# Will this change to a Trainium2 kernel pass its check?

The kernel runs 3 model parts in a row (vith, minicpm2, bitnet) on the 8 cores of one Trainium2 chip. It is written with Tile and Bass and kept as a source tree under src/, which a build step joins into one file. The check builds it, runs it in the instruction-level simulator with the race detector on, and compares the outputs with a reference. The source before the change passes.

## The change

~~~diff
--- a/src/bitnet/config.py
+++ b/src/bitnet/config.py
@@ -4,14 +4,14 @@
 HEADS = KV * GROUP
 QC, KC = D // 8, KV * E // 8
 QKV = QC + 2 * KC
+HALF, COLS = 64, (128, 128, 64)
 HIDDEN, HC, TILES = 3456, 432, 4
 PAIRS = MINE * KV
 SCALE = 0.088388348
-X1 = 1536
+X1, AGAIN = 1536, 1024
 SHARDS = {
     **{f"bitnet_w_{n}": (None, EIGHT) for n in ("q", "k", "v", "o", "gate", "up", "down")},
     "bitnet_k_past": (EIGHT, None, None, None), "bitnet_v_past": (EIGHT, None, None, None),
 }
-PACKED = [("bitnet_g_a", D), ("bitnet_g_m", D)]
-COLUMNS = [("bitnet_cos", 64, 64), ("bitnet_sin", 64, 64)]
+COLUMNS = [("bitnet_cos", 64, 64), ("bitnet_sin", 64, 64), ("bitnet_g_a", D, 128)]
 
--- a/src/bitnet/mlp.py
+++ b/src/bitnet/mlp.py
@@ -5,26 +5,31 @@
 from src.common.weave_cost import SOON, pe
 def up(k):
     k.stream.need("b.wg", "b.wu")
-    nc, hT = k.nc, k.kept["b.h2T"]
+    nc, (main, halves) = k.nc, k.kept["b.h2g"]
+    tiles = [main[:, r, BATCH * m : BATCH * m + BATCH] for r in range(8) for m in range(2)] + [halves[:, BATCH * (2 * i + 1) : BATCH * (2 * i + 2)] for i in range(4)]
     gate, upper = k.bank(FAST, [128, TILES, BATCH]), k.bank(FAST, [128, TILES, BATCH])
+    t, hidT = k.sbuf("b.gated", [128, TILES, BATCH], F32), k.sbuf("b.hidT", [128, TILES, BATCH])
+    parts = ((slice(0, 128), slice(0, TILES - 1)), (slice(0, HC % 128), slice(TILES - 1, TILES)))
     for ps, w in ((gate, k.kept["b.wg"]), (upper, k.kept["b.wu"])):
         for m in range(TILES):
             lo, hi = 128 * m, min(HC, 128 * m + 128)
             for f in range(KT):
-                nc.tensor.matmul(ps[: hi - lo, m, :], w[:, f, lo:hi], hT[:, f, :], start=f == 0, stop=f == KT - 1)
+                nc.tensor.matmul(ps[: hi - lo, m, :], w[:, f, lo:hi], tiles[f], start=f == 0, stop=f == KT - 1)
+        if ps is gate:
+            for part in parts:
+                r = k.kept["b.r2"][part[0], :].unsqueeze(1).to_broadcast([part[0].stop, part[1].stop - part[1].start, BATCH])
+                nc.vector.scalar_tensor_tensor(out=t[part], in0=gate[part], scalar=0.0, in1=r, op0=ALU.max, op1=ALU.mult)
+                nc.scalar.activation(out=t[part], in_=t[part], func=ACT.Square)
+                nc.vector.tensor_tensor(out=t[part], in0=t[part], in1=r, op=ALU.mult)
         yield pe(TILES * KT, BATCH)
-    r, t, hidT = k.sbuf("b.relu", [128, TILES, BATCH], F32), k.sbuf("b.gated", [128, TILES, BATCH], F32), k.sbuf("b.hidT", [128, TILES, BATCH])
-    for rows, tiles in ((slice(0, 128), slice(0, TILES - 1)), (slice(0, HC % 128), slice(TILES - 1, TILES))):
-        part = rows, tiles
-        nc.scalar.activation(out=r[part], in_=gate[part], func=ACT.Relu)
-        nc.vector.tensor_tensor(out=t[part], in0=r[part], in1=upper[part], op=ALU.mult)
-        nc.vector.tensor_tensor(out=hidT[part], in0=t[part], in1=r[part], op=ALU.mult)
+    for part in parts:
+        nc.vector.tensor_tensor(out=hidT[part], in0=t[part], in1=upper[part], op=ALU.mult)
     [hidg] = k.traffic.receive("f", [[128, 8, TILES * BATCH]])
     k.kept["b.hidg"] = hidg
     x, full = k.traffic.piece([hidg[:, :, : (TILES - 1) * BATCH], hidg[: HC % 128, :, (TILES - 1) * BATCH :]]), (TILES - 1) * BATCH
     x.gather(hidg[:, :, :full], hidT[:, : TILES - 1, :].rearrange("p m t -> p (m t)"), "R p c -> S p R c")
     x.gather(hidg[: HC % 128, :, full:], hidT[: HC % 128, TILES - 1, :], "R p c -> S p R c")
-    x.arrive(first=True)
+    x.arrive()
 def down(k):
     k.stream.need("b.wd")
     nc, hidg, w = k.nc, k.kept["b.hidg"], k.kept["b.wd"]
--- a/src/bitnet/norm.py
+++ b/src/bitnet/norm.py
@@ -1,26 +1,63 @@
 import concourse.bass as bass
 from src.bitnet import rows
-from src.bitnet.config import BATCH, D, KT, QC, X1
-from src.common import down, owner
-from src.common.group import FAST
+from src.bitnet.config import AGAIN, BATCH, COLS, D, HALF, KT, QC, X1
+from src.common import down, owner, transpose
+from src.common.group import FAST, place
+from src.common.kit import ALU, F32
 from src.common.weave import Wait
-from src.common.weave_cost import LANDED
+from src.common.weave_cost import LANDED, pe
 from src.minicpm2.config import CFG as MINICPM
+OWN = X1 // 128
+def _tile(x, f):
+    e, c = divmod(128 * f, X1 // 8)
+    n = min(128, X1 // 8 - c)
+    at = [X1 // 8 * place(e) + c] + [X1 // 8 * place(e + 1)] * (n < 128)
+    return [x[:, a : a + n] for a in at]
 def run(k):
-    nc, got, x = k.nc, k.traffic.slots["x"], k.sbuf("b.x", [128, D])
+    got = k.traffic.slots["x"]
     yield from down.sum_shares(k, MINICPM, FAST, k.kept["m.x1f"])
     k.traffic.receive("f", [])
     e = k.traffic.piece([got[:, :X1]])
     owner.gather_rows(e, got[:, :X1], k.kept["m.yf"][:, 0, :])
     e.arrive()
     yield Wait(LANDED)
+    x, gain = got[:BATCH, :X1], k.cols["bitnet_g_a"]
+    hT = k.kept["b.h1T"] = k.sbuf("b.h1T", [128, KT, BATCH])
+    rows.turn(k, [_tile(x, f) for f in range(8)], gain, hT, [(0, "dve"), (OWN, "dve")])
+    yield pe(8, BATCH)
+    rows.turn(k, [_tile(x, f) for f in range(8, OWN)], gain, hT, [(8, "act")])
+    yield pe(4, BATCH)
+def root(k):
+    x = k.traffic.slots["x"][:BATCH, :X1]
+    by, e = x.rearrange("t (j l c) -> t j l c", j=4, l=2), X1 // 8
+    rest = AGAIN - 5 * e
+    twice = [(by[:, :, 0, :], 2.0), (x[:, e : 2 * e], 2.0), (x[:, 3 * e : 3 * e + rest], 1.0)]
+    k.kept["b.r1"] = rows.root(k, ("b.ss", "b.j"), [by[:, 1:, 1, :]], twice)
+    yield 0.0
+def residual(k):
+    nc, x, got = k.nc, k.sbuf("b.x", [128, D]), k.traffic.slots["x"]
     to, from_ = owner.eighths(x[:BATCH, :X1], False), owner.eighths(got[:BATCH, :X1], True)
     nc.vector.tensor_copy(out=to[:, :, 0, :], in_=from_[:, :, 0, :])
     nc.scalar.copy(out=to[:, :, 1, :], in_=from_[:, :, 1, :])
-    nc.vector.tensor_copy(out=x[:BATCH, X1:], in_=x[:BATCH, : D - X1])
-    hT = k.kept["b.h1T"] = k.sbuf("b.h1T", [128, KT, BATCH])
-    yield from rows.turned_norm(k, ("b.ss", "b.hn"), x[:BATCH, :], k.packed["bitnet_g_a"], hT)
-    xres = k.kept["b.xres"] = k.sbuf("b.xres", [128, QC])
+    nc.vector.tensor_copy(out=x[:BATCH, X1:], in_=x[:BATCH, :AGAIN])
+    xres = k.sbuf("b.xres", [128, QC])
     pid = nc.scalar.partition_id()
     nc.scalar.dma_start(out=xres[:BATCH, :], in_=x[:BATCH, bass.ds(pid * QC, QC)])
+    yield 0.0
+    xT, xg, gain = k.sbuf("b.xT", [128, len(COLS), BATCH]), k.sbuf("b.xg", [128, len(COLS), BATCH]), k.kept["b.gain"]
+    ps = transpose.blocks(k, FAST, [xres[:BATCH, 128 * c : 128 * c + n] for c, n in enumerate(COLS)], rows=BATCH)
+    for c, n in enumerate(COLS):
+        nc.vector.tensor_copy(out=xT[:n, c, :], in_=ps[:n, c, :])
+        nc.vector.tensor_scalar(out=xg[:n, c, :], in0=ps[:n, c, :], scalar1=gain[:n, c : c + 1], scalar2=None, op0=ALU.mult)
+    k.kept.update({"b.xT": xT, "b.xg": xg})
+    yield 0.0
+def load_gain(k):
+    nc = k.nc
+    raw, out = k.sbuf("c.gain16", [128, len(COLS)]), k.sbuf("c.gain", [128, len(COLS)], F32)
+    mine = k.ins["bitnet_g_m"][:].rearrange("(r f) -> r f", r=8)[bass.ds(nc.gpsimd.partition_id(), 1), :].squeeze(0)
+    nc.gpsimd.memset(raw[:], 0.0)
+    nc.gpsimd.dma_start(out=raw[:, 0:2], in_=mine[: 2 * 128].rearrange("(m p) -> p m", p=128))
+    nc.gpsimd.dma_start(out=raw[:HALF, 2:3], in_=mine[2 * 128 :].rearrange("(m p) -> p m", p=HALF))
+    nc.gpsimd.tensor_copy(out=out[:], in_=raw[:])
+    k.kept["b.gain"] = out
 
--- a/src/bitnet/oproj.py
+++ b/src/bitnet/oproj.py
@@ -1,31 +1,51 @@
-from src.bitnet import rows
-from src.bitnet.config import BATCH, HEADS, KT, QC
+from src.bitnet.config import BATCH, COLS, D, HALF, HEADS, KT, QC
+from src.common import norms
 from src.common.group import FAST
-from src.common.kit import ALU, F32
+from src.common.kit import ACT, ALU, F32
 from src.common.weave import Wait
 from src.common.weave_cost import SOON, pe
 def run(k):
     k.stream.need("b.wo")
-    nc, w = k.nc, k.kept["b.wo"]
+    nc, w, gain = k.nc, k.kept["b.wo"], k.kept["b.gain"]
+    xT, xg = k.kept["b.xT"], k.kept["b.xg"]
     yield Wait(SOON)
-    mixo, half = k.sbuf("b.mixo", [128, HEADS, BATCH]), HEADS // 2
-    src = k.kept["b.mixg"][:].rearrange("p r (h j) -> p r h j", h=HEADS)
-    dst = mixo[:].rearrange("p h (r j) -> p r h j", r=8)
-    nc.vector.tensor_copy(out=dst[:, :, :half, :], in_=src[:, :, :half, :])
-    nc.scalar.copy(out=dst[:, :, half:, :], in_=src[:, :, half:, :])
-    ps = k.bank(FAST, [128, QC])
-    for f in range(KT):
-        nc.tensor.matmul(ps[:BATCH, :], mixo[:, f, :], w[:, f, :], start=f == 0, stop=f == KT - 1)
-    yield pe(KT, QC)
-    x1 = k.kept["b.x1"] = k.sbuf("b.x1", [128, QC], F32)
-    nc.vector.tensor_tensor(out=x1[:BATCH, :], in0=ps[:BATCH, :], in1=k.kept["b.xres"][:BATCH, :], op=ALU.add)
-    x1h = k.sbuf("b.x1h", [128, QC])
-    nc.scalar.copy(out=x1h[:BATCH, :], in_=x1[:BATCH, :])
-    [xg] = k.traffic.receive("f", [[128, 8, QC]])
-    e = k.traffic.piece([xg])
-    e.gather(xg[:BATCH, :, :], x1h[:BATCH, :], "R t c -> S t R c")
+    mix = k.kept["b.mixg"][:].rearrange("p r (h j) -> p r h j", h=HEADS)
+    ps, h = k.bank(FAST, [128, len(COLS), BATCH]), k.sbuf("b.h2", [128, len(COLS), BATCH])
+    main, halves = k.traffic.receive("f", [[128, 8, 2 * BATCH], [128, 9 * BATCH]])
+    k.kept["b.h2g"] = main, halves
+    e = k.traffic.piece([main, halves])
+    for c, n in enumerate(COLS):
+        for f in range(KT):
+            nc.tensor.matmul(ps[:n, c, :], w[:, f, 128 * c : 128 * c + n], mix[:, :, f, :], start=f == 0, stop=f == KT - 1)
+        nc.vector.scalar_tensor_tensor(out=h[:n, c, :], in0=ps[:n, c, :], scalar=gain[:n, c : c + 1], in1=xg[:n, c, :], op0=ALU.mult, op1=ALU.add)
+        if c == 1:
+            e.gather(main[:], h[:, :2, :].rearrange("p m t -> p (m t)"), "R p c -> S p R c")
+    by = lambda half: halves[HALF * half : HALF * half + HALF, BATCH * (1 - half) : BATCH * (9 - half)].rearrange("p (r t) -> p r t", r=8)
+    for half in range(2):
+        e.gather(by(half), h[:HALF, 2, :], "R p c -> S p R c")
     e.arrive()
-    yield Wait(SOON)
-    hT = k.kept["b.h2T"] = k.sbuf("b.h2T", [128, KT, BATCH])
-    yield from rows.turned_norm(k, ("b.ss2", "b.hm"), xg[:BATCH, :, :].rearrange("t r c -> t (r c)"), k.packed["bitnet_g_m"], hT)
+    yield pe(3 * KT, BATCH)
+    x1T, sq = k.sbuf("b.x1T", [128, len(COLS), BATCH], F32), k.sbuf("b.sq", [128, len(COLS), BATCH], F32)
+    for part in ((slice(0, 128), slice(0, 2)), (slice(0, HALF), slice(2, 3))):
+        nc.vector.tensor_tensor(out=x1T[part], in0=ps[part], in1=xT[part], op=ALU.add)
+        nc.scalar.activation(out=sq[part], in_=x1T[part], func=ACT.Square)
+    total, mine = k.bank(FAST, [1, BATCH]), k.sbuf("b.ss2", [1, BATCH], F32)
+    for c, n in enumerate(COLS):
+        nc.tensor.matmul(total[:], k.ones32[:n, 0:1], sq[:n, c, :], start=c == 0, stop=c == len(COLS) - 1)
+    nc.scalar.copy(out=mine[:1, :], in_=total[:])
+    got = k.traffic.sums
+    e = k.traffic.piece([got[:8, :BATCH]])
+    e.gather(got[:8, :BATCH], mine[:1, :], "R p c -> S (R p) c")
+    e.arrive()
+    ps, x1 = k.bank(FAST, [128, QC]), k.sbuf("b.x1", [128, QC], F32)
+    for c, n in enumerate(COLS):
+        nc.tensor.transpose(ps[:BATCH, 128 * c : 128 * c + n], x1T[:n, c, :], k.ident32[:n, :n])
+    nc.scalar.copy(out=x1[:BATCH, :], in_=ps[:BATCH, :])
+    k.kept["b.x1"] = x1
+def root(k):
+    ps, r = k.bank(FAST, [128, BATCH]), k.sbuf("b.r2", [128, BATCH], F32)
+    k.nc.tensor.matmul(ps[:], k.ones32[:8, :], k.traffic.sums[:8, :BATCH], start=True, stop=True)
+    norms.rstd(k, r[:], ps[:], scale=1.0 / D)
+    k.kept["b.r2"] = r
+    yield 0.0
 
--- a/src/bitnet/plan.py
+++ b/src/bitnet/plan.py
@@ -4,15 +4,14 @@
 REGIONS = [
     ("b.kn", PAIRS * 256, ("b.keys",)), ("b.kT", PAIRS * 256, attn), ("b.v", PAIRS * 256, attn), ("b.turn", 256, attn),
     *[(f"b.w{n}", KT * c * 2, qkv) for n, c in (("q", QC), ("kv", 2 * KC))], ("b.wo", KT * QC * 2, oproj), ("b.wg", KT * HC * 2, up), ("b.wu", KT * HC * 2, up), ("b.wd", 32 * QC * 2, down),
-    ("b.x", D * 2, norm), ("b.ss", 32, norm), ("b.hn", D * 2, norm), ("b.h1T", KT * BATCH * 2, qkv),
+    ("b.x", D * 2, ("b.res",)), ("b.ss", 32, qkv), ("b.ja", D, ("b.root",)), ("b.jd", D, ("b.root",)), ("b.h1T", KT * BATCH * 2, qkv),
     ("b.qkv", QKV * 2, attn),
     ("b.raw", 30 * MINE * 2, attn), ("b.q", NQ * 2, attn), ("b.kr", KV * MINE * 4, attn), ("b.prod", NQ * 2, attn), ("b.s", NQ * 4, attn),
     ("b.sm", 32, attn), *[(f"b.p{a}", 129 * 2, attn) for a in range(2)], *[(f"b.d{a}", 256, attn) for a in range(2)],
     ("b.pT", NQ * 2, attn), ("b.pv", NQ * 4, attn), ("b.mixT", NQ * 2, oproj),
-    ("b.mixo", HEADS * BATCH * 2, oproj),
-    ("b.xres", QC * 2, oproj), ("b.x1", QC * 4, down), ("b.x1h", QC * 2, oproj),
-    ("b.ss2", 32, oproj), ("b.hm", D * 2, oproj), ("b.h2T", KT * BATCH * 2, up),
-    ("b.relu", 4 * BATCH * 4, up), ("b.gated", 4 * BATCH * 4, up), ("b.hidT", 4 * BATCH * 2, down),
+    ("b.xres", QC * 2, ("b.res",)), ("b.xT", 3 * BATCH * 2, oproj), ("b.xg", 3 * BATCH * 2, oproj), ("b.h2", 3 * BATCH * 2, up), ("b.x1T", 3 * BATCH * 4, oproj),
+    ("b.sq", 3 * BATCH * 4, oproj), ("b.ss2", BATCH * 4, up), ("b.x1", QC * 4, down), ("b.r2", BATCH * 4, up),
+    ("b.gated", 4 * BATCH * 4, up), ("b.hidT", 4 * BATCH * 2, down),
     ("b.y", QC * 2, ("end",)),
 ]
 
--- a/src/bitnet/qkv.py
+++ b/src/bitnet/qkv.py
@@ -1,5 +1,6 @@
 from src.bitnet.config import BATCH, D, KC, KT, MINE, QC, QKV
 from src.common.group import FAST
+from src.common.kit import ACT, ALU
 from src.common.weave_cost import pe
 def run(k):
     k.stream.need("b.wq", "b.wkv")
@@ -14,7 +15,9 @@
             nc.tensor.matmul(to, hT[:, f, :], w[:, f, :], start=f == 0, stop=f == KT - 1)
         at += w.shape[2]
     yield pe(KT, QKV)
-    nc.vector.tensor_copy(out=qkv[:BATCH, :], in_=ps[:BATCH, :])
+    r = k.kept["b.r1"]
+    nc.vector.tensor_scalar(out=qkv[:BATCH, :QC], in0=ps[:BATCH, :QC], scalar1=r, scalar2=None, op0=ALU.mult)
+    nc.scalar.activation(out=qkv[:BATCH, QC:], in_=ps[:BATCH, QC:], func=ACT.Copy, scale=r)
     x, at = k.traffic.piece(got), 0
     for t, n in zip(got, (QC, KC, KC)):
         x.scatter(t[:MINE, :].rearrange("j (r f) -> j r f", r=8), qkv[:BATCH, at : at + n], "R (S j) f -> S j R f")
--- a/src/bitnet/rows.py
+++ b/src/bitnet/rows.py
@@ -1,30 +1,37 @@
-from src.bitnet.config import BATCH, D, KT
-from src.common import norms, transpose
+from src.bitnet.config import BATCH, D
+from src.common import norms
 from src.common.group import FAST
-from src.common.kit import ACT, ALU, F32
-from src.common.weave import Wait
-from src.common.weave_cost import pe
-HALF = D // 2
-def turned_norm(k, names, x, gain, dst):
-    nc = k.nc
-    ss, hn = names
-    t, h = k.sbuf(ss, [128, 4], F32), k.sbuf(hn, [128, D])
-    lo, hi = slice(0, HALF), slice(HALF, D)
-    norms.square_sum(k, t[:BATCH, 0:1], x[:, lo], h[:BATCH, lo])
-    nc.vector.tensor_tensor_reduce(out=h[:BATCH, hi], in0=x[:, hi], in1=x[:, hi], scale=1.0, scalar=0.0, op0=ALU.mult, op1=ALU.add, accum_out=t[:BATCH, 1:2])
-    nc.vector.tensor_tensor(out=t[:BATCH, 2:3], in0=t[:BATCH, 0:1], in1=t[:BATCH, 1:2], op=ALU.add)
-    r = t[:BATCH, 3:4]
-    norms.rstd(k, r, t[:BATCH, 2:3], scale=1.0 / D)
-    nc.vector.tensor_scalar(out=h[:BATCH, lo], in0=x[:, lo], scalar1=r, scalar2=None, op0=ALU.mult)
-    nc.scalar.activation(out=h[:BATCH, hi], in_=x[:, hi], func=ACT.Copy, scale=r)
-    yield Wait(1.5)
-    for first, n in ((0, 8), (8, 4), (12, 8)):
-        ps = transpose.blocks(k, FAST, [h[:BATCH, f : D : KT] for f in range(first, first + n)], rows=BATCH)
-        if n == 4:
-            for f in range(first, first + n):
-                nc.scalar.activation(out=dst[:, f, :], in_=ps[:, f - first, :], func=ACT.Copy, scale=gain[:, f : f + 1])
+from src.common.kit import ACT, ALU, BF16, F32
+def turn(k, parts, gain, dst, places):
+    nc, n = k.nc, len(parts)
+    ps = k.bank(FAST, [128, n, BATCH], BF16)
+    for j, runs in enumerate(parts):
+        for i, run in enumerate(runs):
+            m = run.shape[1]
+            nc.tensor.transpose(ps[m * i : m * i + m, j, :], run, k.ident[:BATCH, :BATCH])
+    for at, engine in places:
+        if engine == "act":
+            for j in range(n):
+                nc.scalar.activation(out=dst[:, at + j, :], in_=ps[:, j, :], func=ACT.Copy, scale=gain[:, at + j : at + j + 1])
         else:
-            by = gain[:, first : first + n].unsqueeze(2).to_broadcast([128, n, BATCH])
-            nc.vector.tensor_tensor(out=dst[:, first : first + n, :], in0=ps[:], in1=by, op=ALU.mult)
-        yield pe(n, BATCH)
+            by = gain[:, at : at + n].unsqueeze(2).to_broadcast([128, n, BATCH])
+            nc.vector.tensor_tensor(out=dst[:, at : at + n, :], in0=ps[:], in1=by, op=ALU.mult)
+def root(k, names, on_act, on_dve):
+    nc, (s, junk) = k.nc, names
+    n = len(on_act) + len(on_dve)
+    t = k.sbuf(s, [128, n + 2], F32)
+    size = lambda part: part.shape[1:] if len(part.shape) > 2 else (1, part.shape[1])
+    for j, part in enumerate(on_act):
+        a, b = size(part)
+        to = k.sbuf(f"{junk}a", [128, D // 2])[:BATCH, : a * b]
+        norms.square_sum(k, t[:BATCH, j : j + 1], part, to.rearrange("t (a b) -> t a b", a=a) if len(part.shape) > 2 else to)
+    for j, (part, factor) in enumerate(on_dve, len(on_act)):
+        a, b = size(part)
+        to = k.sbuf(f"{junk}d", [128, D // 2])[:BATCH, : a * b]
+        to = to.rearrange("t (a b) -> t a b", a=a) if len(part.shape) > 2 else to
+        nc.vector.tensor_tensor_reduce(out=to, in0=part, in1=part, scale=factor, scalar=0.0, op0=ALU.mult, op1=ALU.add, accum_out=t[:BATCH, j : j + 1])
+    total, r = t[:BATCH, n : n + 1], t[:BATCH, n + 1 : n + 2]
+    nc.vector.tensor_reduce(out=total, in_=t[:BATCH, :n], axis=norms.AXIS.X, op=ALU.add)
+    norms.rstd(k, r, total, scale=1.0 / D)
+    return r
 
--- a/src/bitnet/weights.py
+++ b/src/bitnet/weights.py
@@ -1,8 +1,8 @@
 from src.common.stream import Load
 KEYS = [Load("b.kn", "keys", "bitnet_k_past", beside=("b.kT",))]
 LOADS = [
-    Load("b.wq", "packed", "bitnet_w_q"), Load("b.wkv", "packed", "bitnet_w_k", "bitnet_w_v"),
+    Load("b.wq", "natural", "bitnet_w_q"), Load("b.wkv", "natural", "bitnet_w_k", "bitnet_w_v"),
     Load("b.v", "values", "bitnet_v_past"), Load("b.wo", "natural", "bitnet_w_o"),
-    Load("b.wg", "packed", "bitnet_w_gate"), Load("b.wu", "packed", "bitnet_w_up"), Load("b.wd", "by_core", "bitnet_w_down"),
+    Load("b.wg", "paired", "bitnet_w_gate"), Load("b.wu", "paired", "bitnet_w_up"), Load("b.wd", "by_core", "bitnet_w_down"),
 ]
 
--- a/src/common/consts.py
+++ b/src/common/consts.py
@@ -22,6 +22,8 @@
     nc = k.nc
     k.ident32 = k.sbuf("c.ident32", [128, 128], F32)
     nc.vector.tensor_copy(out=k.ident32[:], in_=k.ident[:])
+    k.ones32 = k.sbuf("c.ones32", [128, 128], F32)
+    nc.vector.memset(k.ones32[:], 1.0)
     k.swap = k.sbuf("c.swap", [128, 128])
     for j in range(4):
         nc.vector.tensor_copy(out=k.swap[:, 32 * j : 32 * j + 32], in_=k.ident[:, 32 * (j ^ 1) : 32 * (j ^ 1) + 32])
--- a/src/common/exchange.py
+++ b/src/common/exchange.py
@@ -1,18 +1,21 @@
 from contextlib import contextmanager
+from src.common.kit import F32
 CHIP = [list(range(8))]
-PIECES, SENDS = 38, 28
+PIECES, SENDS = 39, 12
 HELD_BACK = 9
 SLOTS = {"f": (7680, 6144), "m": (6144, 6144), "l": (3072, 3072)}
 HELD = {"x": 3072}
+SUMS = 384
 WHOLE = {"v": (512, 1280), "m": (512, 1536)}
 _BYTES = {**{f"{c}{n}": size for c, sizes in SLOTS.items() for n, size in enumerate(sizes)}, **HELD}
-REGIONS = [(f"x.{name}", size, ("end",)) for name, size in _BYTES.items()]
+REGIONS = [*[(f"x.{name}", size, ("end",)) for name, size in _BYTES.items()], ("x.sums", SUMS, ("end",))]
 class Traffic:
     def __init__(self, k):
         self.k, self.taken, self.open, self.turn = k, 0, [], dict.fromkeys(SLOTS, 1)
         self.slots = {name: k.sbuf(f"x.{name}", [128, size // 2]) for name, size in _BYTES.items()}
         self.whole = {name: k.nc.dram_tensor(f"{name}_whole", list(shape), k.bf16, addr_space="Shared") for name, shape in WHOLE.items()}
-        self.outs = [*(t[:] for t in self.slots.values()), *(t[:, :] for t in self.whole.values())]
+        self.sums = k.sbuf("x.sums", [128, SUMS // 4], F32)
+        self.outs = [*(t[:] for t in self.slots.values()), self.sums[:], *(t[:, :] for t in self.whole.values())]
     def receive(self, chain, shapes):
         self.turn[chain] = turn = 1 - self.turn[chain]
         views, at = [], 0
--- a/src/common/norms.py
+++ b/src/common/norms.py
@@ -1,4 +1,4 @@
-from src.common.kit import ACT, ALU, EXP, F32
+from src.common.kit import ACT, ALU, AXIS, EXP, F32
 def rstd(k, out, var, scale=1.0):
     k.tables(EXP)
     k.nc.scalar.activation(out=out, in_=var, func=ACT.Ln, scale=scale, bias=k.eps[: out.shape[0], :])
--- a/src/common/stream.py
+++ b/src/common/stream.py
@@ -39,13 +39,28 @@
             parts.append((t[:, at : at + full, :], src[: 128 * full, :].rearrange("(m p) c -> p m c", p=128)))
             parts.append((t[:rest, at + full : at + full + 1, :], src[128 * full :, :].unsqueeze(1)))
         return t, parts
+    def paired(self, region, name):
+        w = self.k.ins[name]
+        part = w.shape[0] // 8
+        t = self._tile(region, [128, w.shape[0] // 128, w.shape[1]])
+        parts = [(t[:, 2 * r : 2 * r + 2, :], w[part * r : part * r + 256, :].rearrange("(m p) c -> p m c", p=128)) for r in range(8)]
+        for half in range(2):
+            src = w[:, :].rearrange("(i r f) c -> r f i c", r=2, f=part)[half, 256:, :, :]
+            parts.append((t[64 * half : 64 * half + 64, 16:, :], src))
+        return t, parts
     def keys(self, region, name):
         rows = self.k.ins[name][:, :, :, :].rearrange("j h s e -> (j h s) e")
         return self._whole(region, rows.rearrange("(m p r) e -> p m (r e)", p=128, r=2))
     def values(self, region, name):
         return self._whole(region, self.k.ins[name][:, :, :, :].rearrange("j h s e -> s (j h) e"))
-    def natural(self, region, name, rows=128):
-        return self._whole(region, self.k.ins[name][:, :].rearrange("(t p) c -> p t c", p=rows))
+    def natural(self, region, *names, rows=128):
+        from_, at, parts = [self.k.ins[n] for n in names], 0, []
+        t = self._tile(region, [128, from_[0].shape[0] // rows, sum(w.shape[1] for w in from_)])
+        for w in from_:
+            n = w.shape[1]
+            parts += self._by_tiles(t[:rows, :, at : at + n], w[:, :].rearrange("(t p) c -> p t c", p=rows))
+            at += n
+        return t, parts
     def packed(self, region, *names):
         from_, at, parts = [self.k.ins[n] for n in names], 0, []
         t = self._tile(region, [128, from_[0].shape[0] // 128, sum(w.shape[1] for w in from_)])
--- a/src/schedule.py
+++ b/src/schedule.py
@@ -30,12 +30,11 @@
 SHARDS = {**v_config.SHARDS, **m_config.SHARDS, **b_config.SHARDS}
 COLUMNS = [*v_config.COLUMNS, *b_config.COLUMNS]
 OWN_ROWS = [*v_config.OWN_ROWS, *m_config.OWN_ROWS]
-PACKED = b_config.PACKED
 OWN_BYTES = 2 * sum(n // 8 for _, n in OWN_ROWS)
 ALWAYS = [("c.ident", 256), ("c.ident32", 512), ("c.ones", 256), ("c.cols", 512), ("c.eps", 32), ("c.masks", 512), ("c.swap", 256),
-          ("c.unit", 512), ("c.own", OWN_BYTES), ("c.widen", 10 * 256), ("c.packed", 4 * sum(n // 128 for _, n in PACKED))]
+          ("c.unit", 512), ("c.own", OWN_BYTES), ("c.widen", 10 * 256), ("c.ones32", 512), ("c.gain", 16)]
 LONG = ["b.turn", "m.turn", "m.q", "m.k", "m.v", *[f"v.{n}{g.tag}" for g in GROUPS for n in ("mz", "xres")], "v.qk", "v.v"]
-FIRST = [("c.cols16", 256), ("c.eighths", OWN_BYTES), ("c.spread", 256), ("c.packed16", 2 * sum(n // 128 for _, n in PACKED))]
+FIRST = [("c.cols16", 256), ("c.eighths", OWN_BYTES), ("c.spread", 256), ("c.gain16", 8)]
 REGIONS = [*[(n, b, ("end",)) for n, b in ALWAYS], *[(n, b, ("prepare",)) for n, b in FIRST], *v_plan.REGIONS, *m_plan.REGIONS, *b_plan.REGIONS, *exchange.REGIONS]
 def _start(k):
     k.packed = {}
@@ -47,7 +46,7 @@
     v_weights.load_residual(k)
     columns = consts.load_columns(k, "c.cols", COLUMNS, k.nc.gpsimd)
     m_rotation.load(k)
-    k.packed.update(consts.packed_columns(k, "c.packed", PACKED, k.nc.gpsimd))
+    b_norm.load_gain(k)
     for g in GROUPS:
         owner.blank_mix(k, v_config.CFG, g)
     m_rotation.spread(k)
@@ -84,6 +83,7 @@
 def _out(c, g):
     return f"out.{c.tag}{g.tag}", down.deliver, (c, g)
 V, M = v_config.CFG, m_config.CFG
+ROOTS = [("b.root", b_norm.root, ()), ("b.res", b_norm.residual, ()), ("b.root2", b_oproj.root, ())]
 SIDE = [("prepare", _prepare, ()), ("turns", _prepare_rotations, ()), ("b.keys", b_cache.turn, ())]
 OUTS = [_out(c, g) for c in (V, M) for g in GROUPS]
 STORES = [("to.v", down.store, (V, GROUPS, 0)), *[(f"to.m{g.tag}", down.store, (M, (g,), 1)) for g in GROUPS]]
@@ -105,17 +105,17 @@
   m.in.l m.qkv.m
 b.norm:2
   m.att.m m.qkv.l m.att.l:5
-b.norm:1 ~4 b.norm +b.v
-b.qkv
+b.norm b.root +b.v
+b.qkv b.res:1
   m.att.l +b.wo m.mid.m out.vf out.vm out.vl
 b.attn
-  m.mid.l +b.wg +b.wu +b.wd m.mlp.m:4 out.mf to.v to.mf
-b.oproj:3
-  m.mlp.m:5 m.mlp.l:7
-b.oproj b.up
-  m.mlp.m m.mlp.l m.out.m out.mm to.mm
+  m.mid.l +b.wg +b.wu +b.wd b.res m.mlp.m:4 out.mf to.v to.mf
+b.oproj
+  m.mlp.m:5 m.mlp.l:5
+b.root2 b.up
+  m.mlp.m m.mlp.l
 b.down
-  m.out.l out.ml to.b to.ml
+  m.out.m out.mm to.mm m.out.l out.ml to.b to.ml
 """
 def _chain(k, stages):
     return [(stage, partial(function, k, *args)) for stage, function, args in stages]
@@ -126,5 +126,5 @@
     with k.tc.manual_schedule(), exchange.traffic(k):
         _start(k)
         over("start")
-        follow(ORDER, [_chain(k, c) for c in (LEAD, _fill(MIDDLE), _fill(LAST), SIDE, OUTS, STORES)], over, k.stream.load, partial(warm.up, k, g=FAST))
+        follow(ORDER, [_chain(k, c) for c in (LEAD, _fill(MIDDLE), _fill(LAST), SIDE, ROOTS, OUTS, STORES)], over, k.stream.load, partial(warm.up, k, g=FAST))
 
~~~

## Review

The diff sets PIECES to 39 and cuts SENDS from 28 to 12 in src/common/exchange.py, adds a tile x.sums, and drops first=True from an arrive in src/bitnet/mlp.py. Which semaphores do PIECES and SENDS size, and what does receive do with the two slots of a chain?

~~~text
$ cat -n src/common/exchange.py | sed -n '1,80p'
1	from contextlib import contextmanager
2	CHIP = [list(range(8))]
3	PIECES, SENDS = 38, 28
4	HELD_BACK = 9
5	SLOTS = {"f": (7680, 6144), "m": (6144, 6144), "l": (3072, 3072)}
6	HELD = {"x": 3072}
7	WHOLE = {"v": (512, 1280), "m": (512, 1536)}
8	_BYTES = {**{f"{c}{n}": size for c, sizes in SLOTS.items() for n, size in enumerate(sizes)}, **HELD}
9	REGIONS = [(f"x.{name}", size, ("end",)) for name, size in _BYTES.items()]
10	class Traffic:
11	    def __init__(self, k):
12	        self.k, self.taken, self.open, self.turn = k, 0, [], dict.fromkeys(SLOTS, 1)
13	        self.slots = {name: k.sbuf(f"x.{name}", [128, size // 2]) for name, size in _BYTES.items()}
14	        self.whole = {name: k.nc.dram_tensor(f"{name}_whole", list(shape), k.bf16, addr_space="Shared") for name, shape in WHOLE.items()}
15	        self.outs = [*(t[:] for t in self.slots.values()), *(t[:, :] for t in self.whole.values())]
16	    def receive(self, chain, shapes):
17	        self.turn[chain] = turn = 1 - self.turn[chain]
18	        views, at = [], 0
19	        for shape in shapes:
20	            n = 1
21	            for m in shape[1:]:
22	                n *= m
23	            view = self.slots[f"{chain}{turn}"][:, at : at + n]
24	            views.append(view if len(shape) == 2 else view.rearrange("p (a b) -> p a b", a=shape[1]))
25	            at += (n + 15) // 16 * 16
26	        return views
27	    def slot_of(self, view):
28	        return next(t for t in self.slots.values() if t[:].tensor.name == view.tensor.name)
29	    def piece(self, outs):
30	        one = Piece(self.k, self.handle, self.handle.sems[self.taken], self.handle.sems[PIECES + self.taken % SENDS], list(outs))
31	        self.taken += 1
32	        self.open.append(one)
33	        if len(self.open) > HELD_BACK:
34	            self.open.pop(0).settle()
35	        return one
36	    def give_back(self, regions):
37	        late = [one for one in self.open if any(one.reads(r) for r in regions)]
38	        for one in late:
39	            one.settle()
40	        self.open = [one for one in self.open if one not in late]
41	    def close(self):
42	        for one in self.open:
43	            one.settle()
44	class Piece:
45	    def __init__(self, k, handle, landed, sent, outs):
46	        self.k, self.handle, self.landed, self.sent, self.outs = k, handle, landed, sent, outs
47	        self.due, self.sources, self.each = 0, [], k.nc.gpsimd.remote_dma_broadcast_local_sem_inc
48	    def _send(self, out, in_, **word):
49	        self.due += self.handle.remote_dma_broadcast_einops(out, in_, remote_sem=self.landed, local_sem=self.sent, **word)
50	        self.sources.append(in_)
51	    def gather(self, out, in_, pattern, **sizes):
52	        self._send(out, in_, repeat=pattern, sizes=sizes or None)
53	    def scatter(self, out, in_, pattern, **sizes):
54	        self._send(out, in_, rearrange=pattern, sizes=sizes or None)
55	    def arrive(self, first=False):
56	        self.handle.wait_inc(self.landed, self.due, acquire=self.outs, block_collective=first)
57	    def settle(self):
58	        self.handle.wait_inc(self.sent, len(self.sources) * self.each, acquire_for_writing=self.sources, block_collective=True)
59	    def reads(self, region):
60	        return any(s.tensor.name.startswith(region.replace(".", "_") + "_") for s in self.sources)
61	@contextmanager
62	def traffic(k):
63	    k.traffic = Traffic(k)
64	    with k.tc.collective(replica_groups=CHIP, shared_outs=k.traffic.outs, sems=PIECES + SENDS) as k.traffic.handle:
65	        yield
66	        k.traffic.close()
~~~

Lines 30 and 33-34 show landed semaphores used once per piece and sent semaphores reused modulo SENDS, while the tenth open piece settles the oldest; lines 17-26 alternate two slots per chain. From lines 56 and 58: where do the libraries define wait_inc and block_collective?

~~~text
$ grep -rnE 'block_collective|def wait_inc|acquire_for_writing|shared_outs' lib/concourse
(library or docs, not printed)
~~~

The grep pointed to lib/concourse/tile.py lines 607-771 for the collective's wait_inc, and to lib/concourse/open_sends.py line 656 for a message that names such a wait. Following tile.py from line 716: on which engine does a wait run with and without block_collective, and what does each order?

~~~text
$ cat -n lib/concourse/tile.py | sed -n '712,790p'
(library or docs, not printed)
~~~

The grep pointed to lib/concourse/open_sends.py line 656, where a message names waits with block_collective and a critical section. How many sends may be open at once?

~~~text
$ cat -n lib/concourse/open_sends.py | sed -n '590,668p'
(library or docs, not printed)
~~~

tile.py 737-782 showed that a plain arrive, on one of the block's own semaphores, executes nothing itself while later accesses of its acquire buffers wait for the arrivals, and that first=True runs as a Pool wait holding this collective's later sends; the lines read in open_sends.py name no limit on open sends. From the dropped first=True and the longer reads of slots x: which lines in src take pieces, slots and first=True?

~~~text
$ grep -rnE 'first=True|traffic\.(receive|piece|slots|slot_of|give_back|sums)|give_back|\.arrive\(' src
src/minicpm2/mlp.py:18:        slot = k.traffic.slot_of(h)
src/schedule.py:124:        k.arena.over(stage, k.traffic.give_back)
src/common/down.py:6:    got = k.kept[f"{c.tag}.got{g.tag}"] = k.traffic.receive(g.tag, [[128, 8, c.e]] * g.n)
src/common/down.py:19:        x = k.traffic.piece([got[n]])
src/common/down.py:21:        x.arrive()
src/common/down.py:36:    x = k.traffic.piece([rows])
src/common/down.py:39:    x.arrive()
src/common/owner.py:9:    [mixg] = k.traffic.receive(g.tag, [[128, g.n, c.e]])
src/common/owner.py:11:    x = k.traffic.piece([mixg])
src/common/owner.py:13:    x.arrive()
src/common/owner.py:36:        [k.kept[key]] = k.traffic.receive(g.tag, [[128, g.n * 8, c.kt * 16]])
src/common/owner.py:40:    x = k.traffic.piece([out])
src/common/owner.py:42:    x.arrive()
src/common/exchange.py:36:    def give_back(self, regions):
src/vith/mlp.py:17:        k.pipeline.product("v_up", ps[:], pairs, "act", gelu, [w, k.traffic.slot_of(h), k.all_columns], [hid, ps])
src/bitnet/norm.py:10:    nc, got, x = k.nc, k.traffic.slots["x"], k.sbuf("b.x", [128, D])
src/bitnet/norm.py:12:    k.traffic.receive("f", [])
src/bitnet/norm.py:13:    e = k.traffic.piece([got[:, :X1]])
src/bitnet/norm.py:15:    e.arrive()
src/bitnet/mlp.py:22:    [hidg] = k.traffic.receive("f", [[128, 8, TILES * BATCH]])
src/bitnet/mlp.py:24:    x, full = k.traffic.piece([hidg[:, :, : (TILES - 1) * BATCH], hidg[: HC % 128, :, (TILES - 1) * BATCH :]]), (TILES - 1) * BATCH
src/bitnet/mlp.py:27:    x.arrive(first=True)
src/bitnet/mlp.py:41:    [k.kept["b.yg"]] = [yg] = k.traffic.receive("f", [[128, 8, QC]])
src/bitnet/mlp.py:42:    x = k.traffic.piece([yg])
src/bitnet/mlp.py:44:    x.arrive()
src/bitnet/attention.py:77:    [mixg] = k.traffic.receive("f", [[128, 8, NQ]])
src/bitnet/attention.py:79:    x = k.traffic.piece([mixg])
src/bitnet/attention.py:81:    x.arrive()
src/bitnet/qkv.py:7:    got = k.kept["b.qkvg"] = k.traffic.receive("f", [[128, D], [128, D // 4], [128, D // 4]])
src/bitnet/qkv.py:18:    x, at = k.traffic.piece(got), 0
src/bitnet/qkv.py:22:    x.arrive()
src/bitnet/oproj.py:24:    [xg] = k.traffic.receive("f", [[128, 8, QC]])
src/bitnet/oproj.py:25:    e = k.traffic.piece([xg])
src/bitnet/oproj.py:27:    e.arrive()
~~~

The grep showed mlp.py:27 holds the one first=True in src, and schedule.py:124 settles early through give_back, which thins the open list and may let a piece stay open past twelve later ones: the first hazard. Where are k.arena.over, k.sbuf, k.bank, AXIS, place and load_columns defined?

~~~text
$ grep -rnE 'def (over|sbuf|bank|place|load_columns|natural|_by_tiles|follow)\b|give_back|give\(|AXIS =|AXIS\b.*=|HELD_BACK|^class Arena|COLUMNS = |"natural"|^FAST|^GROUPS|^BATCH|^D, |MINE =|BANKS|b\.yg' src
src/minicpm2/config.py:3:D, HEADS, WIDTH, HIDDEN = 1536, 24, 64, 3840
src/minicpm2/config.py:5:MINE = 3
src/minicpm2/config.py:15:COLUMNS = []
src/minicpm2/weights.py:9:    Load("m.wdown", "natural", "minicpm2_w_down", rows=ROWS),
src/schedule.py:31:COLUMNS = [*v_config.COLUMNS, *b_config.COLUMNS]
src/schedule.py:123:    def over(stage):
src/schedule.py:124:        k.arena.over(stage, k.traffic.give_back)
src/common/kit.py:3:ACT, ALU, AXIS = mybir.ActivationFunctionType, mybir.AluOpType, mybir.AxisListType
src/common/kit.py:17:    def sbuf(self, region, shape, dtype=BF16):
src/common/kit.py:19:    def bank(self, g, shape, dtype=F32):
src/common/arena.py:4:class Arena:
src/common/arena.py:35:    def over(self, stage, before):
src/common/stream.py:47:    def natural(self, region, name, rows=128):
src/common/stream.py:73:    def _by_tiles(self, out, in_):
src/common/weave.py:19:def follow(order, chains, over, load, warm):
src/common/consts.py:29:    nc.vector.tensor_reduce(out=k.unit[:, 0, :], in_=k.ident[:].rearrange("p (o u) -> p u o", o=8), axis=AXIS.X, op=ALU.add)
src/common/consts.py:35:def load_columns(k, region, table, queue):
src/common/exchange.py:4:HELD_BACK = 9
src/common/exchange.py:33:        if len(self.open) > HELD_BACK:
src/common/exchange.py:36:    def give_back(self, regions):
src/common/softmax.py:3:    k.nc.vector.tensor_reduce(out=out, in_=s, axis=AXIS.X, op=ALU.max, negate=True)
src/common/group.py:4:def place(eighth):
src/common/group.py:24:FAST = Group("f", (0,), (0, 1, 2))
src/common/group.py:27:GROUPS = (FAST, MIDDLE, LAST)
src/vith/config.py:3:D, HEADS, WIDTH, HIDDEN = 1280, 16, 80, 5120
src/vith/config.py:5:MINE = HEADS // 8
src/vith/config.py:17:HEAD_COLUMNS = [("vith_b_q", COLS, WIDTH), ("vith_b_k", COLS, WIDTH)]
src/vith/config.py:18:COLUMNS = [("vith_b_up", HIDDEN // 8, 128)]
src/vith/weights.py:8:    Load("v.wup", "grouped", "vith_w_up"), Load("v.wdown", "natural", "vith_w_down"),
src/build.py:181:    def place(name):
src/bitnet/config.py:2:D, KT, BATCH, MINE = 2560, 20, 96, 12
src/bitnet/config.py:16:COLUMNS = [("bitnet_cos", 64, 64), ("bitnet_sin", 64, 64)]
src/bitnet/mlp.py:41:    [k.kept["b.yg"]] = [yg] = k.traffic.receive("f", [[128, 8, QC]])
src/bitnet/mlp.py:46:    k.nc.scalar.dma_start(out=k.outs[2][:, :], in_=k.kept["b.yg"][:BATCH, :, :].rearrange("t r c -> t (r c)"))
src/bitnet/attention.py:46:    nc.vector.tensor_reduce(out=most, in_=logits[:HALF, :, :], axis=AXIS.X, op=ALU.max, negate=True)
src/bitnet/weights.py:5:    Load("b.v", "values", "bitnet_v_past"), Load("b.wo", "natural", "bitnet_w_o"),
~~~

The grep put Arena.over at src/common/arena.py:35 but did not show when it gives back; AXIS is at kit.py:3, FAST has banks (0, 1, 2) at group.py:24, and vith/config.py:18 gives five column blocks. From schedule.py:124: at which stage does the arena call give_back with which regions, and where are tiles placed?

~~~text
$ cat -n src/common/arena.py | sed -n '1,60p'
1	from concourse import mybir
2	USABLE = 206 * 1024
3	BANK = 2048
4	class Arena:
5	    def __init__(self, pool, regions):
6	        self.pool, self.count, self.peak = pool, 0, 0
7	        self.live = {}
8	        self.size = {name: (size + 31) // 32 * 32 for name, size, _ in regions}
9	        self.open = {name: {*last} for name, _, last in regions}
10	        assert len(self.size) == len(regions), "a region is listed twice"
11	    def _place(self, size, top):
12	        taken = sorted(self.live.values())
13	        gaps, at = [], 0
14	        for o, n in [*taken, (USABLE, 0)]:
15	            if o - at >= size:
16	                gaps.append((at, o))
17	            at = max(at, o + n)
18	        assert gaps, f"no room for {size} bytes in {sorted((o, n, r) for r, (o, n) in self.live.items())}"
19	        if top:
20	            return min(gaps, key=lambda g: (g[1] - g[0], -g[1]))[1] - size
21	        return gaps[0][0]
22	    def reserve(self, regions, top=False):
23	        for r in sorted(regions, key=lambda r: -self.size[r]) if top else regions:
24	            self.live[r] = (self._place(self.size[r], top), self.size[r])
25	    def tile(self, region, shape, dtype, top=False):
26	        need = 2 if dtype == mybir.dt.bfloat16 else 4
27	        for n in shape[1:]:
28	            need *= n
29	        assert need <= self.size[region], f"{region}: {need} bytes in {self.size[region]}"
30	        if region not in self.live:
31	            self.live[region] = (self._place(self.size[region], top), self.size[region])
32	            self.peak = max(self.peak, sum(n for _, n in self.live.values()))
33	        self.count += 1
34	        return self.pool.tile([128, *shape[1:]], dtype, name=f"{region.replace('.', '_')}_{self.count}", offset=self.live[region][0])
35	    def over(self, stage, before):
36	        mine = [r for r in self.live if stage in self.open[r]]
37	        for region in mine:
38	            self.open[region].discard(stage)
39	        free = [r for r in mine if not self.open[r]]
40	        before(free)
41	        for region in free:
42	            del self.live[region]
43	class Banks:
44	    def __init__(self, pool):
45	        self.pool, self.count = pool, 0
46	    def tile(self, bank, shape, dtype):
47	        self.count += 1
48	        return self.pool.tile(shape, dtype, name=f"bank{bank}_{self.count}", offset=bank * BANK)
~~~

arena.py 35-42 answers: when a stage ends, the regions whose last stages are past go to give_back and are freed, so a piece with a short-lived source settles early and one with a long-lived source stays in open. arena.py:29 asserts tile sizes. From schedule.py:124: in which order do the stages run, and which groups take part, so the pieces can be numbered?

~~~text
$ cat -n src/schedule.py | sed -n '52,130p'
52	        owner.blank_mix(k, v_config.CFG, g)
53	    m_rotation.spread(k)
54	    m_qkv.prepare(k)
55	    k.kept["widen"] = widen.prepare(k, "c.widen", v_config.D, m_config.D)
56	    consts.make_masks(k)
57	    v_start.run(k)
58	    consts.make_others(k)
59	    k.kept["prepare"] = own, columns
60	def _prepare(k):
61	    own, columns = k.kept["prepare"]
62	    k.own = consts.own_rows(k, MIDDLE, OWN_ROWS, own)
63	    v_weights.residual(k)
64	    k.cols = consts.columns(k, "c.cols", MIDDLE, *columns)
65	    yield 0.5
66	def _prepare_rotations(k):
67	    b_cache.rotation(k)
68	    m_rotation.prepare(k)
69	    yield 1.0
70	LEAD = [
71	    ("v.att.f", v_attention.run, (FAST,)), ("v.mid.f", v_mid.run, (FAST,)), ("v.mlp.f", v_mlp.run, (FAST,)),
72	    ("m.in.f", m_enter.run, (FAST,)), ("m.qkv.f", m_qkv.run, (FAST,)), ("m.att.f", m_attention.run, (FAST,)),
73	    ("m.mid.f", m_mid.run, (FAST,)), ("m.mlp.f", m_mlp.run, (FAST,)),
74	    ("b.norm", b_norm.run, ()), ("b.qkv", b_qkv.run, ()), ("b.attn", b_attention.run, ()), ("b.oproj", b_oproj.run, ()),
75	    ("b.up", b_mlp.up, ()), ("b.down", b_mlp.down, ()), ("to.b", b_mlp.store, ()),
76	]
77	def _fill(g):
78	    t, a = g.tag, (g,)
79	    return [
80	        (f"v.att.{t}", v_attention.run, a), (f"v.mid.{t}", v_mid.run, a), (f"v.mlp.{t}", v_mlp.run, a), (f"m.in.{t}", m_enter.run, a),
81	        (f"m.qkv.{t}", m_qkv.run, a), (f"m.att.{t}", m_attention.run, a), (f"m.mid.{t}", m_mid.run, a), (f"m.mlp.{t}", m_mlp.run, a),
82	        (f"m.out.{t}", m_mlp.out, a),
83	    ]
84	def _out(c, g):
85	    return f"out.{c.tag}{g.tag}", down.deliver, (c, g)
86	V, M = v_config.CFG, m_config.CFG
87	SIDE = [("prepare", _prepare, ()), ("turns", _prepare_rotations, ()), ("b.keys", b_cache.turn, ())]
88	OUTS = [_out(c, g) for c in (V, M) for g in GROUPS]
89	STORES = [("to.v", down.store, (V, GROUPS, 0)), *[(f"to.m{g.tag}", down.store, (M, (g,), 1)) for g in GROUPS]]
90	LOADS = [*v_weights.LOADS, *b_weights.KEYS, *m_weights.LOADS, *b_weights.LOADS]
91	ORDER = """
92	v.att.f:2 ~3 v.att.f:2 ~1 v.att.f:2 ~1 v.att.f
93	  v.att.m:5 v.att.l:3 v.att.m:1 prepare v.att.m:5 v.att.l:1 turns v.att.m v.att.l
94	v.mid.f:3 ~1 v.mid.f:1 ~2 v.mid.f
95	  +m.wa +m.wb +m.wv +b.kn ~4 v.mid.m:5 ~1 v.mid.m
96	v.mlp.f
97	  v.mid.l:4 ~1 v.mid.l +m.wo v.mlp.m:6
98	m.in.f
99	  b.keys +m.wg +m.wu v.mlp.m:2
100	m.qkv.f m.att.f
101	  v.mlp.m v.mlp.l:6 +m.wdown
102	m.mid.f:3 ~1 m.mid.f
103	  v.mlp.l +b.wq +b.wkv m.in.m
104	m.mlp.f
105	  m.in.l m.qkv.m
106	b.norm:2
107	  m.att.m m.qkv.l m.att.l:5
108	b.norm:1 ~4 b.norm +b.v
109	b.qkv
110	  m.att.l +b.wo m.mid.m out.vf out.vm out.vl
111	b.attn
112	  m.mid.l +b.wg +b.wu +b.wd m.mlp.m:4 out.mf to.v to.mf
113	b.oproj:3
114	  m.mlp.m:5 m.mlp.l:7
115	b.oproj b.up
116	  m.mlp.m m.mlp.l m.out.m out.mm to.mm
117	b.down
118	  m.out.l out.ml to.b to.ml
119	"""
120	def _chain(k, stages):
121	    return [(stage, partial(function, k, *args)) for stage, function, args in stages]
122	def run(k):
123	    def over(stage):
124	        k.arena.over(stage, k.traffic.give_back)
125	    k.arena.reserve([n for n, *_ in (*exchange.REGIONS, *ALWAYS)] + LONG)
126	    with k.tc.manual_schedule(), exchange.traffic(k):
127	        _start(k)
128	        over("start")
129	        follow(ORDER, [_chain(k, c) for c in (LEAD, _fill(MIDDLE), _fill(LAST), SIDE, OUTS, STORES)], over, k.stream.load, partial(warm.up, k, g=FAST))
~~~

schedule.py 91-119 gives the order: leading stages with fill stages interleaved, and the v and m chains each run for f, m and l. down.py lines 6-39 hold pieces by the earlier grep. From the semaphore hazard: how many pieces does each of down's functions take, and from which source tiles, so that their give_back point can be found?

~~~text
$ cat -n src/common/down.py | sed -n '1,60p'
1	from src.common import owner
2	from src.common.kit import ALU
3	from src.common.weave import Wait
4	from src.common.weave_cost import BIG, LANDED, pe
5	def scatter_shares(k, c, g, hid, w):
6	    got = k.kept[f"{c.tag}.got{g.tag}"] = k.traffic.receive(g.tag, [[128, 8, c.e]] * g.n)
7	    for n, i in enumerate(g.tiles):
8	        part = k.sbuf(f"{c.tag}.part{i}", [128, c.d])
9	        chains = []
10	        for j in range(4):
11	            pairs = []
12	            for m in range(c.tiles):
13	                columns = w[: c.rows, m, :].rearrange("p (l j c) -> p j l c", l=2, j=4)[:, j]
14	                pairs.append((hid[: c.rows, m, 128 * n : 128 * n + 128], columns))
15	            chains.append((slice(2 * c.e * j, 2 * c.e * (j + 1)), pairs))
16	        for two in (chains[:2], chains[2:]):
17	            k.pipeline.columns(f"{c.tag}_down", two, [k.bank(g, [128, 2 * c.e]) for _ in two], part, [hid, w])
18	            yield pe(2 * c.tiles, 2 * c.e)
19	        x = k.traffic.piece([got[n]])
20	        x.scatter(got[n][:], part[:], "R (S u) (o f) -> S (o u) R f", o=8)
21	        x.arrive()
22	    yield Wait(LANDED if g.leads else BIG)
23	def sum_shares(k, c, g, x1):
24	    nc, got = k.nc, k.kept[f"{c.tag}.got{g.tag}"]
25	    y = k.kept[f"{c.tag}.y{g.tag}"] = k.sbuf(f"{c.tag}.y{g.tag}", [128, g.n, c.e])
26	    for t in range(g.n):
27	        ps = k.bank(g, [128, c.e])
28	        for r in range(8):
29	            nc.tensor.matmul(ps[:], k.ident[:], got[t][:, r, :], start=r == 0, stop=r == 7)
30	        nc.vector.scalar_tensor_tensor(out=y[:, t, :], in0=ps[:], scalar=c.branch, in1=x1[:, t, :], op0=ALU.mult, op1=ALU.add)
31	        yield pe(8, c.e)
32	    k.kept[f"{c.tag}.summed{g.tag}"] = True
33	def deliver(k, c, g):
34	    k.stream.need(f"{c.tag}.summed{g.tag}")
35	    y, rows = k.kept[f"{c.tag}.y{g.tag}"], _rows(k, c, g)
36	    x = k.traffic.piece([rows])
37	    for t in range(g.n):
38	        owner.gather_rows(x, rows[128 * t : 128 * t + 128, :], y[:, t, :])
39	    x.arrive()
40	    yield 0.0
41	def store(k, c, groups, n):
42	    if "pid" not in k.kept:
43	        k.kept["pid"] = k.nc.sync.partition_id()
44	    with k.tc.If(k.kept["pid"] == 0):
45	        for g in groups:
46	            to, from_ = owner.eighths(k.outs[n][128 * g.first : 128 * g.first + g.tokens, :], False), owner.eighths(_rows(k, c, g), True)
47	            for l in range(2):
48	                k.nc.sync.dma_start(out=to[:, :, l, :], in_=from_[:, :, l, :])
49	    yield 0.0
50	def _rows(k, c, g):
51	    return k.traffic.whole[c.tag][128 * g.first : 128 * g.first + g.tokens, :]
~~~

down.py 7-20 gives one share piece per tile from part{i}, and 36-38 one delivery piece per group from y. That did not show when those regions end. From arena.py 36-40 and the region names: which last stage does the m plan list give for part, y and other region names, so early and late settles can be told apart?

~~~text
$ grep -rnE '^ +\*?\[?\(f?"\{?[vmc]\.?[a-zA-Z0-9{}.]*\}?[a-zA-Z.{}0-9]*",|^ +\*\[\(|last|^[a-z_, ]+ = .*"(end|[vm]\.(att|mid|mlp|in|qkv|out))|^ +\*_?each|^def |^ +for [a-z, ]+ in GROUPS' src/minicpm2/plan.py
5:def _group(g):
9:        (f"m.x{t}", n * E * 2, mid), (f"m.n1s{t}", 2 * n * 4, enter), (f"m.n1j{t}", E * 4, enter), (f"m.n1h{t}", n * E * 2, enter),
10:        *[(f"m.h1T{t}{i}", KT * 32, mid) for i in range(n)],
11:        *[(f"m.{s}{j}{t}", n * b, qkv) for s, b in (("raw", 256), ("ra", 512), ("rb", 512)) for j in range(2)], (f"m.vT{t}", n * 256, qkv),
12:        (f"m.negmax{t}", n * MINE * 2, att), (f"m.rs{t}", MINE * 4, att), *[(f"m.p{j}{t}", 4 * MINE * 256, att) for j in range(2)],
13:        (f"m.mix{t}", n * COLS * 2, mlp), (f"m.mixg{t}", n * E * 2, mid), (f"m.mz{t}", n * KT * 96, mid),
14:        (f"m.x1{t}", n * E * 4, ("b.norm",) if t == "f" else (f"m.out.{t}",)),
15:        (f"m.n2s{t}", 2 * n * 4, mid), (f"m.n2j{t}", E * 4, mid), (f"m.n2h{t}", n * E * 2, mid),
16:        *[(f"m.h2T{t}{i}", KT * 32, (f"out.m{t}",)) for i in range(n)],
17:        *[(f"m.silu{j}{t}", n * 512, mlp) for j in range(2)], (f"m.hid{t}", MT * n * 256, mlp),
18:        *[(f"m.part{i}", D * 2, (f"out.m{t}",)) for i in g.tiles],
19:        (f"m.y{t}", n * E * 2, ("end",)),
22:    *[(f"m.w{n}", KT * c * 2, ALL("m.qkv")) for n, c in (("a", 2 * WIDTH), ("b", 2 * WIDTH), ("v", WIDTH))],
23:    *[(f"m.{n}{s}", 4 * w * 2, ("turns",)) for n in ("cos", "sin") for s, w in (("", 32), ("4", 128))], ("m.turn", 2048, ALL("m.qkv")),
24:    ("m.q", 4 * MINE * 256, ALL("m.att")), ("m.k", 1024, ALL("m.att")), ("m.v", 4 * (WIDTH + 1) * 2, ALL("m.att")),
25:    ("m.wo", KT * D * 2, ALL("m.mid")),
26:    ("m.wg", KT * 960, ALL("m.mlp")), ("m.wu", KT * 960, ALL("m.mlp")), ("m.wdown", MT * D * 2, ALL("m.mlp")),
~~~

down.py also showed that line 38 passes rows to owner.gather_rows. owner.py lines 9-13 and 36-42 hold the other group pieces by the earlier grep. Which source tiles do owner's pieces name, and how many pieces does each call take per group?

~~~text
$ cat -n src/common/owner.py | sed -n '1,60p'
1	from src.common.kit import ALU, F32
2	from src.common.weave_cost import pe
3	def blank_mix(k, c, g):
4	    t = k.kept[f"{c.tag}.mz{g.tag}"] = k.sbuf(f"{c.tag}.mz{g.tag}", [128, c.kt, g.n, 48])
5	    k.nc.gpsimd.memset(t[:], 0.0)
6	def turn(k, c, out, rows):
7	    k.nc.vector.transpose(out=out.rearrange("p (l b) u -> p b l u", l=2), in_=rows.rearrange("p (e b) -> p b e", b=c.nb))
8	def send_mix(k, c, g, mix):
9	    [mixg] = k.traffic.receive(g.tag, [[128, g.n, c.e]])
10	    k.kept[f"{c.tag}.mixg{g.tag}"] = mixg
11	    x = k.traffic.piece([mixg])
12	    x.scatter(mixg[:], mix[:], "R (S u) i f -> S (R u) i f")
13	    x.arrive()
14	def turned_mix(k, c, g):
15	    mz, mixg = k.kept[f"{c.tag}.mz{g.tag}"], k.kept[f"{c.tag}.mixg{g.tag}"]
16	    for t in range(g.n):
17	        turn(k, c, mz[:, :, t, 16:32], mixg[:, t, :])
18	    return mz
19	def output_product(k, c, g, mz, w, residual, sums=None):
20	    nc = k.nc
21	    x1 = k.kept[f"{c.tag}.x1{g.tag}"] = k.sbuf(f"{c.tag}.x1{g.tag}", [128, g.n, c.e], F32)
22	    for t in range(g.n):
23	        ps = k.bank(g, [128, c.e])
24	        for f in range(c.kt):
25	            for half in range(2):
26	                for j in range(4):
27	                    at = c.e * (4 * half + j)
28	                    first, last = f == half == 0, f == c.kt - 1 and half == 1
29	                    nc.tensor.matmul(ps[32 * j : 32 * j + 32, :], mz[:, f, t, 16 - 16 * half : 48 - 16 * half], w[:, f, at : at + c.e], start=first, stop=last)
30	        kw = {} if sums is None else {"accum_out": sums[:, t : t + 1]}
31	        nc.vector.scalar_tensor_tensor(out=x1[:, t, :], in0=ps[:], scalar=c.branch, in1=residual[:, t, :], op0=ALU.mult, op1=ALU.add, **kw)
32	        yield pe(8 * c.kt, 40)
33	def gather_turned(k, c, g, name, t, h):
34	    key = f"{c.tag}.{name}g{g.tag}"
35	    if t == 0:
36	        [k.kept[key]] = k.traffic.receive(g.tag, [[128, g.n * 8, c.kt * 16]])
37	    hT = k.sbuf(f"{c.tag}.{name}T{g.tag}{t}", [128, c.kt, 16])
38	    turn(k, c, hT[:], h)
39	    out = k.kept[key][:, 8 * t : 8 * t + 8, :]
40	    x = k.traffic.piece([out])
41	    x.gather(out, hT[:].rearrange("p f u -> p (f u)"), "R p c -> S p R c")
42	    x.arrive()
43	def tokens(g, gathered, f):
44	    return gathered[:, :, 16 * f : 16 * f + 16]
45	def gather_rows(x, out, rows):
46	    x.gather(out, rows, "R (o u) f -> S (R u) (o f)", o=8)
47	def eighths(rows, in_place_order):
48	    return rows.rearrange("t (j l c) -> t j l c" if in_place_order else "t (l j c) -> t j l c", j=4, l=2)
~~~

owner.py 11 and 40 answer: one mix piece per group and one turned piece per tile; the m plan grep showed m.part and m.h2T ending at out.m and m.y at end. From schedule.py's v_plan.REGIONS and down.py:35-38: when do v.y, v.part, the v turned tiles and b.y end, and where does weave call over for a finished stage?

~~~text
$ grep -rnE '\(f"v\.[a-zA-Z0-9]+\{(t|i)\}|\("b\.y", |over\(|^ +(att|mlp|mid|enter|attn|qkv|up|oproj|own)\b.* = |^(attn|mlp|qkv|up)\b.* = |\(f"\{?v?\.?(y|part)' src
src/minicpm2/plan.py:7:    enter, qkv, att, mid, mlp = ((f"m.{s}.{t}",) for s in ("in", "qkv", "att", "mid", "mlp"))
src/schedule.py:46:    own = consts.load_own_rows(k, OWN_ROWS)
src/schedule.py:61:    own, columns = k.kept["prepare"]
src/schedule.py:123:    def over(stage):
src/schedule.py:124:        k.arena.over(stage, k.traffic.give_back)
src/schedule.py:128:        over("start")
src/common/arena.py:35:    def over(self, stage, before):
src/common/weave.py:18:        self.over(self.stages.pop(0)[0])
src/vith/norm.py:10:        x_t = k.sbuf(f"v.xt{i}", [128, D])
src/vith/start.py:11:    k.kept["v.x"] = [k.sbuf(f"v.xt{i}", [128, D]) for i in range(4)]
src/vith/start.py:23:    hn = k.sbuf(f"v.hn{i}", [128, D])
src/vith/start.py:28:    hT = k.sbuf(f"v.hT{i}", [128, KT, 128])
src/vith/plan.py:7:    att, mid, mlp = ((f"{s}.{t}",) for s in ("v.att", "v.mid", "v.mlp"))
src/vith/plan.py:9:        (f"v.p0{t}", n * 1024, att), (f"v.p1{t}", n * 1024, att), (f"v.negmax{t}", n * MINE * 2, att), (f"v.rs{t}", MINE * 4, att),
src/vith/plan.py:10:        (f"v.mix{t}", n * COLS * 2, mlp), (f"v.mixg{t}", n * E * 2, mid), (f"v.mz{t}", n * KT * 96, mid),
src/vith/plan.py:11:        (f"v.x1{t}", n * E * 4, mid), (f"v.sum{t}", n * 4, mid), (f"v.xres{t}", n * E * 4, mid),
src/vith/plan.py:12:        (f"v.n2s{t}", 3 * n * 4, mid), (f"v.n2j{t}", E * 4, mid), (f"v.n2h{t}", n * E * 2, mid),
src/vith/plan.py:13:        (f"v.x1d{t}", n * E * 4, (f"m.in.{t}",)),
src/vith/plan.py:14:        *[(f"v.h2T{t}{i}", KT * 32, (f"m.in.{t}",)) for i in range(n)], (f"v.hid{t}", MT * n * 256, mlp),
src/vith/plan.py:15:        *[(f"v.part{i}", D * 2, (f"m.qkv.{t}",)) for i in g.tiles],
src/vith/plan.py:16:        (f"v.y{t}", n * E * 2, ("end",)),
src/vith/plan.py:19:    *[(f"v.xt{i}", 2 * D, ("start",)) for i in range(4)], *[(f"v.hn{i}", 2 * D, ("start",)) for i in range(4)],
src/vith/plan.py:20:    *[(f"v.st{i}", 128, ("start",)) for i in range(4)], ("v.packed", 8 * KT, ("start",)), ("v.packed16", 4 * KT, ("start",)),
src/vith/plan.py:22:    *[(f"v.hT{i}", 2 * D, ("start",)) for i in range(4)],
src/vith/plan.py:24:    *[(f"v.tok{i}", 2 * COLS * 2, ("start",)) for i in range(2)],
src/bitnet/mlp.py:39:    y = k.sbuf("b.y", [128, QC])
src/bitnet/plan.py:16:    ("b.y", QC * 2, ("end",)),
src/bitnet/attention.py:66:    own = k.kept["b.raw"][:, 25 * MINE :].rearrange("p (h j) -> p h j", h=KV).unsqueeze(2).to_broadcast([128, KV, GROUP, MINE])
src/bitnet/qkv.py:8:    qkv = k.sbuf("b.qkv", [128, QKV])
~~~

plan.py:16 of vith, minicpm2:19 and bitnet:16 answer that v.y, m.y and b.y end at end, vith plan.py:15 that v.part ends at m.qkv; weave.py:18 calls over when a stage is popped. The piece order then leaves an out.v delivery open when piece 38 takes its sent semaphore. Does the check report that shared semaphore as a race?

## Verdict

1. The change adds the sums piece (PIECES 39), cuts SENDS from 28 to 12, drops first=True and moves m.out.m, out.mm and to.mm behind b.down.
2. Slot overwrites: mlp.py's yg reads y, likely made from hidg, which waits for every core's hidT, computed after the upper matmuls. That data order likely replaces first=True. x.sums takes one piece.
3. Regions: arena.py:29 asserts sizes and arena.py:18 room; the peak was not computed, so it stays open, as do the PSUM banks.
4. Sent semaphores: exchange.py:30 takes taken % SENDS, while lines 33-34 settle the oldest only when ten are open. give_back (36-40) removes pieces by their source regions, whatever their age, so a piece may outlive twelve successors.
5. Likely numbering from the order: b.qkv 20, m.att.l 21, m.mid.m 22-23, out.v 24-26, b.attn 27, m.mid.l 28, out.mf 29, b.oproj 30-31, m.mlp.m, b.up and m.mlp.l 32-35, b.down 36, out.mm 37, out.ml 38. v.y ends at end, so give_back does not settle 24-26.
6. After b.oproj frees 27 and b.up frees 30 and 31, likely {24, 25, 26, 28, 29, 32, 33, 34, 35} are open, so b.down's 36 is likely the tenth and settles 24. b.down and out.mm then free more pieces, so ten are likely not reached again and 26 stays open until close. 38 % 12 = 26 % 12 = 2: increments of 38 can meet the wait for 26. With 28, 38 shared with 10, whose v.part source ended at m.qkv.m. This risk weighs most and likely fires.

Forecast: semaphore race.

## The check

~~~text
tile_stack_vith_minicpm2_bitnet.py: 45 modules, 1681 lines
E   concourse.bass_interp.WorkerRaceCondition: Worker process crashed during simulation: 2 (exit code 1), 3 (exit code 1), 5 (exit code 1), 6 (exit code 1), 7 (exit code 1)
E   Worker 2 raised bass_rust.SemaphoreRace: Pool (I-4513) waits for semaphore $154 collective_40_88 >= 64, which can be met by Pool (I-3272) (incremented it to 48), Pool (I-3273) (incremented it to 64) and also by Pool (I-4483) (incremented it to 80), Pool (I-4484) (incremented it to 96): on hardware the wait may pass after either.
E   (The other workers' errors are in this exception's `raised`, and on stderr.)
1 failed
~~~

## Finding the cause

The check raised SemaphoreRace: a Pool wait for collective_40_88 to reach 64 can be met by I-3272 and I-3273, and also by I-4483 and I-4484. Index 40 is PIECES 39 plus 1. From check.log: what do the other workers' errors name, and is there any other kind of error?

~~~text
$ grep -rnE 'SemaphoreRace|I-3272|I-3273|I-4483|I-4484|I-4513|down\.py|owner\.py|exchange\.py|raised' check.log
29:bass_rust.SemaphoreRace: Pool (I-4513) waits for semaphore $154 collective_40_88 >= 64, which can be met by Pool (I-3272) (incremented it to 48), Pool (I-3273) (incremented it to 64) and also by Pool (I-4483) (incremented it to 80), Pool (I-4484) (incremented it to 96): on hardware the wait may pass after either.
43:bass_rust.SemaphoreRace: Pool (I-4513) waits for semaphore $154 collective_40_88 >= 64, which can be met by Pool (I-3272) (incremented it to 48), Pool (I-3273) (incremented it to 64) and also by Pool (I-4483) (incremented it to 80), Pool (I-4484) (incremented it to 96): on hardware the wait may pass after either.
57:bass_rust.SemaphoreRace: Pool (I-4513) waits for semaphore $154 collective_40_88 >= 64, which can be met by Pool (I-3272) (incremented it to 48), Pool (I-3273) (incremented it to 64) and also by Pool (I-4483) (incremented it to 80), Pool (I-4484) (incremented it to 96): on hardware the wait may pass after either.
71:bass_rust.SemaphoreRace: Pool (I-4513) waits for semaphore $154 collective_40_88 >= 64, which can be met by Pool (I-3272) (incremented it to 48), Pool (I-3273) (incremented it to 64) and also by Pool (I-4483) (incremented it to 80), Pool (I-4484) (incremented it to 96): on hardware the wait may pass after either.
85:bass_rust.SemaphoreRace: Pool (I-4513) waits for semaphore $154 collective_40_88 >= 64, which can be met by Pool (I-3272) (incremented it to 48), Pool (I-3273) (incremented it to 64) and also by Pool (I-4483) (incremented it to 80), Pool (I-4484) (incremented it to 96): on hardware the wait may pass after either.
100:E   Worker 2 raised bass_rust.SemaphoreRace: Pool (I-4513) waits for semaphore $154 collective_40_88 >= 64, which can be met by Pool (I-3272) (incremented it to 48), Pool (I-3273) (incremented it to 64) and also by Pool (I-4483) (incremented it to 80), Pool (I-4484) (incremented it to 96): on hardware the wait may 
101:E   (The other workers' errors are in this exception's `raised`, and on stderr.)
~~~

check.log lines 29, 43, 57, 71 and 85 print the same SemaphoreRace on collective_40_88 and no printed line of it names another kind of error; those lines did not show the source lines of the instructions. Does the changed kernel pass with the former number of sent semaphores, and do the outputs match the reference?

The message names collective_40_88: with PIECES 39, index 40 is sent semaphore 1, shared by pieces 1, 13, 25 and 37 through taken % SENDS in exchange.py:30. A Pool wait for 64 can be met by I-3272 and I-3273, which reach 48 and 64, and by I-4483 and I-4484, which reach 80 and 96. Likely the first pair is piece 25 (out.vm) and the second is piece 37 (out.mm). v.y ends at end, so give_back does not settle piece 25; give_back removes younger pieces, so fewer than ten stay open and lines 33-34 do not settle it either. Its wait comes late, after the sends of piece 37 on the same semaphore. The change from SENDS 28 to 12 likely set it off.

~~~diff
--- a/src/common/exchange.py
+++ b/src/common/exchange.py
@@ -1,7 +1,7 @@
 from contextlib import contextmanager
 from src.common.kit import F32
 CHIP = [list(range(8))]
-PIECES, SENDS = 39, 12
+PIECES, SENDS = 39, 28
 HELD_BACK = 9
 SLOTS = {"f": (7680, 6144), "m": (6144, 6144), "l": (3072, 3072)}
 HELD = {"x": 3072}
~~~

With 28 sent semaphores, pieces 28 to 38 share with pieces 0 to 10, which are likely settled well before, since their sources end early or ten open pieces pushed them out. The semaphore race likely disappears and the kernel likely passes; a different hazard of the change, hidden so far by the race, remains possible.

~~~text
tile_stack_vith_minicpm2_bitnet.py: 45 modules, 1681 lines
Relative error of output 0 in the simulator: 3.727e-03
Relative error of output 1 in the simulator: 4.155e-03
Relative error of output 2 in the simulator: 7.010e-03
1 passed
~~~

## Why

In src/common/exchange.py a piece takes its sent semaphore by taken % SENDS. It is settled as the oldest when a tenth piece is open, when give_back gets a region that it reads, or at close. The change cut SENDS from 28 to 12, and the run raised SemaphoreRace: Pool wait I-4513 for collective_40_88 to reach 64 could be met by increments to 48 and 64, or by later ones to 80 and 96. Restoring 28, the single edit, made the check pass with the rest of the change kept. The messages do not name the pieces (likely out.vm and out.mm), and the runs do not show whether moving out.mm mattered. Settling here follows open pieces, ending regions and the close, not the semaphore's next turn: reuse after 12 pieces failed in the changed order, while 28 held in both orders.

Read before the verdict: src/common/exchange.py:1-80, lib/concourse/tile.py:712-790, lib/concourse/open_sends.py:590-668, src/common/arena.py:1-60, src/schedule.py:52-130, src/common/down.py:1-60, src/common/owner.py:1-60.
